# Will this change to a Trainium2 kernel pass its check?

The kernel runs 3 model parts in a row (starcoder3, gmlpb, pe) on the 8 cores of one Trainium2 chip. It is written with Tile and Bass and kept as a source tree under src/, which a build step joins into one file. The check builds it, runs it in the instruction-level simulator with the race detector on, and compares the outputs with a reference. The source before the change passes.

## The change

~~~diff
--- a/src/common/collect.py
+++ b/src/common/collect.py
@@ -3,7 +3,7 @@
 def shifted(k, count, shift, rows):
     return k.mem["wide"][0:count, 128 - shift : 128 - shift + rows]
 def add_parts(k, bank, received, rows, extra, between=lambda i: None):
-    psum = k.bank(bank)[0:rows, 0 : received[0].shape[-1]]
+    psum = k.bank(bank)[0:rows, :]
     pairs = [(picker(k, t, rows), part) for t, part in enumerate(received)] + extra
     for i, (w, m) in enumerate(pairs):
         between(i)
--- a/src/common/parts.py
+++ b/src/common/parts.py
@@ -10,7 +10,7 @@
         k = self.k
         bank = self.banks.take(k.PE)
         each = ready if isinstance(ready, list) else [ready] + [None] * len(pairs)
-        psum = k.bank(bank)[0 : out.shape[0], 0 : out.shape[1]]
+        psum = k.bank(bank)[0 : out.shape[0], :]
         for i, (w, m) in enumerate(pairs):
             k.PE.wait(each[i])
             product = k.pe.matmul(psum, w, m, start=i == 0, stop=i == len(pairs) - 1)
--- a/src/common/weave.py
+++ b/src/common/weave.py
@@ -1,5 +1,4 @@
 from src.common.order import section
-from src.common.setup import idle
 def weave(k, att, steps, heads, mixed_out, pieces, act_turns=lambda i: i % 3 == 2):
     mixed, n = {}, len(steps)
     for i in range(n + 2):
@@ -24,14 +23,12 @@
                 mixed[u] = att.out_credit[before.bank] = k.ACT.mark(k.act.copy(out, psum))
         yield i
     return mixed
-def run(k, name, att, banks, iterations, it, mix, before=None, after=None, spare=0):
+def run(k, name, att, banks, iterations, it, mix, before=None, after=None):
     with section(k, name):
         if before:
             before()
         for _ in range(iterations):
             next(it)
-        if spare:
-            idle(k, spare, banks)
         att.over(mix)
         banks.over(k)
         if after:
--- a/src/gmlpb/layer.py
+++ b/src/gmlpb/layer.py
@@ -64,6 +64,5 @@
         pe_layer.early_loads(k, "tables", "gm_zr01")
         rows.collect(k, 0, "gm_x")
         block(k, 1, lambda: k.mem["gm_x"][:], meet, lambda: k.rest.send(meet, range(2)))
-        pe_layer.early_loads(k, "repeated", "gm_zr11")
-    low.write()
+    return low
 
--- a/src/pe/attend.py
+++ b/src/pe/attend.py
@@ -8,7 +8,6 @@
 from src.pe.config import COLS, DIM, HEADS, P, TILES, TOKENS
 from src.pe.owned import scale
 OUT = BANKS["mixed"]
-EXTRA = 7
 def query_tile(k, t, head):
     m, dims, bank = k.mem, slice(DIM * head, DIM * head + DIM), OUT
     return Tile(
@@ -34,8 +33,8 @@
         if i == 2:
             scaled.append(scale(k, 0))
         t, one = divmod(i - HEADS - 2, HEADS)
-        if i >= EXTRA and extra:
-            others = [lambda mixed, one=extra.pop(0): one(banks)]
+        if extra and i >= 7:
+            others = [lambda mixed, work=extra.pop(0): work(banks)]
         else:
             others = [lambda mixed: idle(k, (5, 4, 3, 3, 2)[min(i, 4)], banks)]
         return ([lambda mixed: project(t, one, mixed)] if 0 <= t < TILES else []) + others
@@ -48,6 +47,12 @@
             for piece in pieces(i):
                 piece(mixed)
         yield
-    run_woven(k, "pe_att", att, banks, HEADS * TILES + 3, everything(), "pe_mix")
+    def early():
+        for name in weights.buffers:
+            k.ACT.mark(k.act.copy(m[name][:, 0:1], m["minus_half"][:, 0:1]))
+            k.DVE.mark(k.dve.tensor_copy(m[name][:, 1:2], m["minus_half"][:, 0:1]))
+        k.ACT.wait_own()
+        k.DVE.wait_own()
+    run_woven(k, "pe_att", att, banks, HEADS * TILES + 3, everything(), "pe_mix", early)
     assert COLS == HEADS and TOKENS == P * TILES
 
--- a/src/pe/config.py
+++ b/src/pe/config.py
@@ -7,5 +7,4 @@
 SCALE = 0.125
 UP_BLOCKS = HIDDEN // CORES // P
 COLS = WIDTH // 512
-QUARTER = WIDTH // 4
 
--- a/src/pe/layer.py
+++ b/src/pe/layer.py
@@ -6,7 +6,7 @@
 from src.common.setup import idle, table, warm
 from src.gmlpb import rows
 from src.pe import attend, enter, loads, mlp, owned, qkv
-from src.pe.config import COLS, QUARTER, TILES, WIDTH
+from src.pe.config import COLS, TILES
 def early_loads(k, name, behind):
     repeated = [("pe_scales", ("ls_a", "ls_m")), ("pe_bias", ("b_o", "b_down"))]
     what = {
@@ -25,17 +25,16 @@
 def gather(k, meet, name):
     for half in range(2):
         meet.gather_turned(k.mem[f"{name}{half}"][:], k.mem[f"{name}_own{half}"])
-def run(k):
+def run(k, before):
     m = k.mem
     y1 = Output(k, "y1", lambda t: m["gm_y"][16 * t : 16 * t + 16, :], 512, k.outs[1][:, :], range(4))
-    quarters = [m[f"pe_out{q}"] for q in range(WIDTH // QUARTER)]
-    y2 = LastOutput(k, quarters, lambda t, cols: m[f"pe_y{cols.start // QUARTER}"][16 * t : 16 * t + 16, :], k.outs[2], range(TILES))
+    halves = [m[f"pe_out{j}"] for j in range(COLS)]
+    y2 = LastOutput(k, halves, lambda t, cols: m[f"pe_y{cols.start // 512}"][16 * t : 16 * t + 16, :], k.outs[2], range(TILES))
     recv = [m[f"pe_recv{t}{j}"][:] for t in range(TILES) for j in range(COLS)]
     high = [k.rest.output(range(2))] + [k.rest.output(range(t, t + 1)) for t in range(2, 5)]
-    roots = [one.all[:] for one in (y1, *high)] + [one[:] for one in quarters]
+    roots = [one.all[:] for one in (y1, *high)] + [half[:] for half in halves]
     outs = [m[f"pe_h{i}"][:] for i in range(2)] + recv + [m[f"pe_h2{i}"][:] for i in range(2)] + roots
-    outs += [m[f"pe_mlp_recv{t}{q}"][:] for q in range(len(quarters)) for t in range(TILES)]
-    n = len(outs) - (TILES - 1) * len(quarters) + 2
+    n = len(outs) + len(recv) + 2
     rows.collect(k, 1, "gm_y")
     with meeting(k, outs + k.rest.buffers(range(2, 5)), n=n, phases=2, roots=len(roots)) as meet:
         k.rest.fill("pe_norm")
@@ -48,7 +47,8 @@
         k.rest.fill("pe_h")
         late_loads(k)
         k.rest.sums(5)
-        y1.write()
+        for one in (*before, y1):
+            one.write()
         qkv.run(k)
         table(k, ACT.Exp)
         k.rest.send(meet, range(4, 5))
@@ -63,7 +63,7 @@
         with section(k, "pe_mid"):
             sums, turns, spare = Ring([0, 1]), Ring([2, 3]), Ring([4])
             owned.collect_attention(k, sums)
-            idle(k, 8, spare)
+            idle(k, 12, spare)
             owned.norm(k, turns)
             sums.over(k)
             turns.over(k)
@@ -76,7 +76,7 @@
         for one in high[2:]:
             one.send(meet)
         owned.base(k, 1, lambda cols: m["pe_x4"][:, cols])
-        warm(k, 18, "pe_h2")
+        warm(k, 21, "pe_h2")
         for one in high[1:]:
             one.write()
         with section(k, "pe_mlp"):
@@ -85,13 +85,11 @@
             mlp.down(k, parts, ready)
             banks.over(k)
             parts.banks.over(k)
-        for q in range(len(quarters)):
-            meet.scatter_rows(*((m[f"pe_mlp_recv{t}{q}"][:], m[f"pe_mlp_part{t}{q}"][:]) for t in range(TILES)))
+        send_parts(k, meet, [(t, j) for j in range(COLS) for t in range(TILES)])
         warm(k, 6, "end")
-        for q in range(len(quarters)):
-            with section(k, f"pe_end{q}"):
-                received = [f"pe_mlp_recv{t}{q}" for t in range(TILES)]
-                k.over(owned.collect_piece(k, received, QUARTER * q, m[f"pe_y{q}"][:], Ring([q])), f"pe_y{q}")
-            y2.send(meet, q)
-            y2.write(q)
+        for j in range(COLS):
+            with section(k, f"pe_end{j}"):
+                k.over(owned.collect_piece(k, j, m[f"pe_y{j}"][:], Ring([j])), f"pe_y{j}")
+            y2.send(meet, j)
+            y2.write(j)
 
--- a/src/pe/mlp.py
+++ b/src/pe/mlp.py
@@ -1,6 +1,6 @@
 from src.common.kern import ACT
 from src.common.rows import by_tile, natural
-from src.pe.config import HALF, KT, P, QUARTER, TILES, TOKENS, UP_BLOCKS, WIDTH
+from src.pe.config import COLS, HALF, KT, P, TILES, TOKENS, UP_BLOCKS
 def up(k, banks):
     m, points, used = k.mem, [], [banks.take(k.PE) for _ in range(UP_BLOCKS)]
     for half in range(2):
@@ -19,9 +19,9 @@
     return points
 def down(k, parts, ready):
     m = k.mem
-    for q in range(WIDTH // QUARTER):
+    for j in range(COLS):
         for t in range(TILES):
-            name, cols = f"pe_mlp_part{t}{q}", slice(QUARTER * q, QUARTER * (q + 1))
+            cols = slice(512 * j, 512 * j + 512)
             pairs = [(m["pe_hid"][:, b, P * t : P * t + P], m["pe_wdown"][:, b, cols]) for b in range(UP_BLOCKS)]
-            parts.group(name, m[name][:], pairs, ready)
+            parts.group(f"pe_part{t}{j}", m[f"pe_part{t}{j}"][:], pairs, ready)
 
--- a/src/pe/owned.py
+++ b/src/pe/owned.py
@@ -18,18 +18,17 @@
     for b in range(w.shape[1]):
         point = k.DVE.mark(k.dve.tensor_tensor(w[:, b, :], w[:, b, :], k.mem["pe_scales"][:, which, :], OP.mult))
     return point
-def collect_piece(k, received, first, out, banks):
-    m, bank, parts = k.mem, banks.take(k.PE), [k.mem[name][:] for name in received]
-    psum, summed = add_parts(k, bank, parts, ROWS, [])
+def collect_piece(k, j, out, banks):
+    m, bank, cols = k.mem, banks.take(k.PE), slice(512 * j, 512 * j + 512)
+    psum, summed = add_parts(k, bank, [m[f"pe_recv{t}{j}"][:] for t in range(TILES)], ROWS, [])
     k.DVE.wait(summed)
-    cols = slice(first, first + parts[0].shape[-1])
     point = k.DVE.mark(k.dve.tensor_tensor(out, psum, m["pe_x4"][:, cols], OP.add))
     banks.free(point)
     return point
 def collect_attention(k, banks):
     for j in range(COLS):
         x4, stats = k.mem["pe_x4"][:, 512 * j : 512 * j + 512], k.mem["small"][0:ROWS, 12 + 6 * j : 18 + 6 * j]
-        collect_piece(k, [f"pe_recv{t}{j}" for t in range(TILES)], 512 * j, x4, banks)
+        collect_piece(k, j, x4, banks)
         k.DVE.wait_own()
         k.DVE.mark(k.dve.bn_stats(stats, x4))
 def norm(k, turns):
--- a/src/pe/plan.py
+++ b/src/pe/plan.py
@@ -1,5 +1,5 @@
 from src.common.kern import BF16, F32
-from src.pe.config import COLS, HALF, KT, QUARTER, ROWS, TILES, TOKENS, UP_BLOCKS, WIDTH
+from src.pe.config import COLS, HALF, KT, ROWS, TILES, TOKENS, UP_BLOCKS, WIDTH
 from src.starcoder3.plan import RA, RB, RC, RD, RE, RF, SLOT
 def place(k, places):
     at, s = k.mem.place, places["att"]
@@ -32,16 +32,13 @@
     at("pe_mix", [128, TOKENS], BF16, places["mix"], ("pe_att", "pe_att"))
     for t in range(TILES):
         for j in range(COLS):
-            at(f"pe_part{t}{j}", [128, 512], BF16, RA + 12800 + 2048 * t + 1024 * j, ("pe_att", "pe_mid"))
-            at(f"pe_recv{t}{j}", [128, 512], BF16, RA + 18944 + 2048 * t + 1024 * j, ("pe_in", "pe_mid"))
+            at(f"pe_part{t}{j}", [128, 512], BF16, RA + 12800 + 2048 * t + 1024 * j, ("pe_att", "pe_mlp"))
+            at(f"pe_recv{t}{j}", [128, 512], BF16, RA + 18944 + 2048 * t + 1024 * j, ("pe_in", "pe_mlp"))
     at("pe_x4", [ROWS, WIDTH], F32, RA + 25088, ("pe_in", "pe_mlp"))
     at("pe_n2", [ROWS, WIDTH], BF16, RD + 29696, ("pe_mid", "pe_mid"))
     at("pe_hid", [128, UP_BLOCKS, TOKENS], BF16, places["mix"] + 768, ("pe_mlp", "pe_mlp"))
-    for q in range(WIDTH // QUARTER):
-        at(f"pe_y{q}", [ROWS, QUARTER], BF16, RD + 31744 + 512 * q, ("pe_mlp", "end"))
-        at(f"pe_out{q}", [128, TILES, QUARTER], BF16, RB + SLOT + 1536 * q, ("pe_in", "end"))
-        for t in range(TILES):
-            at(f"pe_mlp_recv{t}{q}", [128, QUARTER], BF16, RB + 512 * (TILES * q + t), ("pe_in", "pe_mlp"))
-            at(f"pe_mlp_part{t}{q}", [128, QUARTER], BF16, RB + 3 * SLOT + 512 * (TILES * q + t), ("pe_mlp", "pe_mlp"))
+    for j in range(COLS):
+        at(f"pe_y{j}", [ROWS, 512], BF16, RD + 31744 + 1024 * j, ("pe_mlp", "end"))
+        at(f"pe_out{j}", [128, TILES, 512], BF16, RB + SLOT + 3072 * j, ("pe_in", "end"))
     assert COLS == 2
 
--- a/src/schedule.py
+++ b/src/schedule.py
@@ -25,6 +25,6 @@
     layer.queries(k)
     layer.attention(k)
     layer.mlp(k)
-    gm_layer.run(k)
-    pe_layer.run(k)
+    low = gm_layer.run(k)
+    pe_layer.run(k, [low])
 
--- a/src/starcoder3/attend.py
+++ b/src/starcoder3/attend.py
@@ -55,8 +55,8 @@
     def mixed_out(self, t):
         psum = self.k.bank(OUT)[:, 0 : P * HEADS].rearrange("q (h t) -> q h t", h=HEADS)
         return self.k.mem["sc_mix"][:, :, P * t : P * t + P], psum
-    def run(self, name, iterations, before=None, spare=0):
-        run_woven(self.k, name, self.att, self.banks, iterations, self.it, "sc_mix", before, self.over, spare)
+    def run(self, name, iterations, before=None):
+        run_woven(self.k, name, self.att, self.banks, iterations, self.it, "sc_mix", before, self.over)
 def send(k, meet, t, pieces=range(COLS)):
     cols = slice(512 * pieces.start, 512 * pieces.stop)
     meet.scatter_rows((k.mem[f"sc_recv{t}"][:, cols], k.mem[f"sc_part{t}"][:, cols]))
--- a/src/starcoder3/layer.py
+++ b/src/starcoder3/layer.py
@@ -48,9 +48,9 @@
     queries = q.Queries(k)
     m, woven = k.mem, attend.Woven(k, queries)
     outs = [m[f"sc_recv{t}"][:] for t in range(TILES)] + [m[f"sc_h2{c.name}{g}"][:] for c in CHUNKS for g in range(PIECES)]
-    woven.run("sc_att0", 5, lambda: queries.run(woven.att), spare=5)
+    woven.run("sc_att0", 5, lambda: queries.run(woven.att))
     with meeting(k, outs, n=len(outs) + 1, phases=3) as meet:
-        woven.run("sc_att0b", 3, spare=3)
+        woven.run("sc_att0b", 3)
         attend.send(k, meet, 0)
         woven.run("sc_att0c", 2)
         attend.send(k, meet, 1)
@@ -78,7 +78,7 @@
             parts.banks.over(k)
         k.stream.hold([f"sc_h2A{PIECES - 1}"])
         k.stream.send([loads.w_up(k, 3)])
-        warm(k, 6, "up")
+        warm(k, 5, "up")
         attend.send(k, meet, TILES - 1)
         meet.phase_over()
         k.stream.hold([f"sc_recv{TILES - 1}"])
~~~

## Review

The diff reuses pe_part and pe_recv tiles for the second scatter, drops early_loads of "repeated" in src/gmlpb/layer.py, and moves low.write() into src/pe/layer.py. Where does src/pe/layer.py define the tables that early_loads brings in, and how are n, outs and the scatters counted in run?

~~~text
$ cat -n src/pe/layer.py | sed -n '1,80p'
1	from src.common.exchange import meeting
2	from src.common.kern import ACT
3	from src.common.order import Ring, section
4	from src.common.parts import Parts
5	from src.common.root import LastOutput, Output
6	from src.common.setup import idle, table, warm
7	from src.gmlpb import rows
8	from src.pe import attend, enter, loads, mlp, owned, qkv
9	from src.pe.config import COLS, QUARTER, TILES, WIDTH
10	def early_loads(k, name, behind):
11	    repeated = [("pe_scales", ("ls_a", "ls_m")), ("pe_bias", ("b_o", "b_down"))]
12	    what = {
13	        "tables": lambda: [loads.tables(k)],
14	        "qkv": lambda: [loads.w_qkv(k)],
15	        "o": lambda: [loads.weights(k, "o")],
16	        "repeated": lambda: [loads.repeated(k, *one) for one in repeated],
17	    }
18	    k.stream.hold([behind])
19	    k.stream.send(what[name]())
20	def late_loads(k):
21	    k.stream.send([loads.weights(k, "down"), loads.weights(k, "up")])
22	def send_parts(k, meet, pieces):
23	    for t, j in pieces:
24	        meet.scatter_rows((k.mem[f"pe_recv{t}{j}"][:], k.mem[f"pe_part{t}{j}"][:]))
25	def gather(k, meet, name):
26	    for half in range(2):
27	        meet.gather_turned(k.mem[f"{name}{half}"][:], k.mem[f"{name}_own{half}"])
28	def run(k):
29	    m = k.mem
30	    y1 = Output(k, "y1", lambda t: m["gm_y"][16 * t : 16 * t + 16, :], 512, k.outs[1][:, :], range(4))
31	    quarters = [m[f"pe_out{q}"] for q in range(WIDTH // QUARTER)]
32	    y2 = LastOutput(k, quarters, lambda t, cols: m[f"pe_y{cols.start // QUARTER}"][16 * t : 16 * t + 16, :], k.outs[2], range(TILES))
33	    recv = [m[f"pe_recv{t}{j}"][:] for t in range(TILES) for j in range(COLS)]
34	    high = [k.rest.output(range(2))] + [k.rest.output(range(t, t + 1)) for t in range(2, 5)]
35	    roots = [one.all[:] for one in (y1, *high)] + [one[:] for one in quarters]
36	    outs = [m[f"pe_h{i}"][:] for i in range(2)] + recv + [m[f"pe_h2{i}"][:] for i in range(2)] + roots
37	    outs += [m[f"pe_mlp_recv{t}{q}"][:] for q in range(len(quarters)) for t in range(TILES)]
38	    n = len(outs) - (TILES - 1) * len(quarters) + 2
39	    rows.collect(k, 1, "gm_y")
40	    with meeting(k, outs + k.rest.buffers(range(2, 5)), n=n, phases=2, roots=len(roots)) as meet:
41	        k.rest.fill("pe_norm")
42	        enter.stats(k)
43	        enter.norm(k)
44	        gather(k, meet, "pe_h")
45	        owned.base(k, 0, lambda cols: m["gm_y"][0:48, :])
46	        k.rest.send(meet, range(2, 4))
47	        y1.send(meet)
48	        k.rest.fill("pe_h")
49	        late_loads(k)
50	        k.rest.sums(5)
51	        y1.write()
52	        qkv.run(k)
53	        table(k, ACT.Exp)
54	        k.rest.send(meet, range(4, 5))
55	        high[0].send(meet)
56	        attend.run(k, k.rest.pieces(3))
57	        send_parts(k, meet, [(t, j) for t in range(TILES) for j in range(COLS)])
58	        k.rest.sums(2)
59	        k.sends.hold([f"pe_recv{TILES - 1}{COLS - 1}"])
60	        high[1].send(meet)
61	        high[0].write()
62	        warm(k, 6, "pe_parts")
63	        with section(k, "pe_mid"):
64	            sums, turns, spare = Ring([0, 1]), Ring([2, 3]), Ring([4])
65	            owned.collect_attention(k, sums)
66	            idle(k, 8, spare)
67	            owned.norm(k, turns)
68	            sums.over(k)
69	            turns.over(k)
70	            spare.over(k)
71	        table(k, ACT.Gelu_apprx_tanh)
72	        gather(k, meet, "pe_h2")
73	        meet.phase_over()
74	        with section(k, "pe_scale"):
75	            owned.scale(k, 1)
76	        for one in high[2:]:
77	            one.send(meet)
78	        owned.base(k, 1, lambda cols: m["pe_x4"][:, cols])
79	        warm(k, 18, "pe_h2")
80	        for one in high[1:]:
~~~

Lines 10-19 show that "repeated" loads pe_scales and pe_bias when the key is asked for; the other early_loads callers were not in those lines. The diff removes one such call from src/gmlpb/layer.py. Which lines of src/ call early_loads, load the repeated tables, or read pe_scales and pe_bias?

~~~text
$ grep -rnE 'early_loads|repeated|pe_scales|pe_bias|ls_a|b_down|\blow\b|minus_half|add_parts\(|collect_piece\(|spare=|QUARTER|gm_zr11' src
src/starcoder3/down.py:7:    at, part, cols = P * (t - chunk.first), "high" if j else "low", slice(512 * max(0, j - 1), 512 * max(1, j))
src/starcoder3/down.py:15:    for some in [[pair] for pair in pairs] if which == "low" else [pairs]:
src/starcoder3/down.py:21:    psum, summed = add_parts(k, bank, received, rows, residual)
src/starcoder3/down.py:35:    psum, summed = add_parts(k, bank, received, rows, [])
src/starcoder3/layer.py:51:    woven.run("sc_att0", 5, lambda: queries.run(woven.att), spare=5)
src/starcoder3/layer.py:53:        woven.run("sc_att0b", 3, spare=3)
src/starcoder3/layer.py:60:        woven.extra = [lambda mixed, j=j: residual.collect_piece(k, A, j, woven.banks) for j in range(COLS)]
src/starcoder3/layer.py:85:        k.stream.send([loads.w_down(k, b, "low") for b in range(UP_BLOCKS)] + [gm_loads.positions(k, b) for b in range(2)])
src/starcoder3/layer.py:87:        residual.add_bias(k, A, "b_down")
src/starcoder3/layer.py:95:        residual.add_bias(k, B, "b_down")
src/starcoder3/layer.py:104:            residual.collect_piece(k, B, j, sums)
src/starcoder3/layer.py:111:        parts = Parts(k, Ring(BANKS["low"]))
src/starcoder3/layer.py:119:        down.send(k, meet, "low", A.tiles)
src/starcoder3/layer.py:127:        down.send(k, meet, "low", range(B.first, TILES - 1))
src/starcoder3/loads.py:34:    cols = {"low": slice(0, 512), "high": slice(512, WIDTH)}[part]
src/starcoder3/attend.py:58:    def run(self, name, iterations, before=None, spare=0):
src/starcoder3/residual.py:10:def collect_piece(k, chunk, j, banks):
src/starcoder3/residual.py:13:    psum, summed = add_parts(k, bank, [m[f"sc_recv{t}"][:, cols] for t in chunk.tiles], rows, [])
src/pe/owned.py:10:        bias = m["pe_bias"][:, which, :]
src/pe/owned.py:11:        k.DVE.mark(k.dve.tensor_tensor(bias, bias, m["pe_scales"][0:ROWS, which, :], OP.mult))
src/pe/owned.py:15:            k.DVE.mark(k.dve.tensor_tensor(m["pe_x4"][:, cols], before(cols), m["pe_bias"][:, which, cols], OP.add))
src/pe/owned.py:19:        point = k.DVE.mark(k.dve.tensor_tensor(w[:, b, :], w[:, b, :], k.mem["pe_scales"][:, which, :], OP.mult))
src/pe/owned.py:21:def collect_piece(k, received, first, out, banks):
src/pe/owned.py:23:    psum, summed = add_parts(k, bank, parts, ROWS, [])
src/pe/owned.py:32:        collect_piece(k, [f"pe_recv{t}{j}" for t in range(TILES)], 512 * j, x4, banks)
src/pe/config.py:10:QUARTER = WIDTH // 4
src/pe/layer.py:9:from src.pe.config import COLS, QUARTER, TILES, WIDTH
src/pe/layer.py:10:def early_loads(k, name, behind):
src/pe/layer.py:11:    repeated = [("pe_scales", ("ls_a", "ls_m")), ("pe_bias", ("b_o", "b_down"))]
src/pe/layer.py:16:        "repeated": lambda: [loads.repeated(k, *one) for one in repeated],
src/pe/layer.py:31:    quarters = [m[f"pe_out{q}"] for q in range(WIDTH // QUARTER)]
src/pe/layer.py:32:    y2 = LastOutput(k, quarters, lambda t, cols: m[f"pe_y{cols.start // QUARTER}"][16 * t : 16 * t + 16, :], k.outs[2], range(TILES))
src/pe/layer.py:94:                k.over(owned.collect_piece(k, received, QUARTER * q, m[f"pe_y{q}"][:], Ring([q])), f"pe_y{q}")
src/pe/mlp.py:3:from src.pe.config import HALF, KT, P, QUARTER, TILES, TOKENS, UP_BLOCKS, WIDTH
src/pe/mlp.py:22:    for q in range(WIDTH // QUARTER):
src/pe/mlp.py:24:            name, cols = f"pe_mlp_part{t}{q}", slice(QUARTER * q, QUARTER * (q + 1))
src/pe/plan.py:2:from src.pe.config import COLS, HALF, KT, QUARTER, ROWS, TILES, TOKENS, UP_BLOCKS, WIDTH
src/pe/plan.py:10:    at("pe_scales", [128, 2, WIDTH], BF16, RC + 3 * SLOT + 1024, ("pe_in", "pe_mlp"))
src/pe/plan.py:11:    at("pe_bias", [ROWS, 2, WIDTH], BF16, RC + SLOT + 1024, ("pe_in", "pe_mlp"))
src/pe/plan.py:40:    for q in range(WIDTH // QUARTER):
(68 lines in all)
~~~

The list stopped at 40 of 68 lines: src/pe/owned.py:10-19 reads pe_scales and pe_bias, placed at src/pe/plan.py:10-11, but the callers in src/gmlpb/ were cut off. In src/gmlpb/layer.py, which the diff edits, does another early_loads of "repeated" remain, behind what, and what does low hold?

~~~text
$ cat -n src/gmlpb/layer.py | sed -n '1,70p'
1	from src.common.exchange import meeting
2	from src.common.order import section
3	from src.common.root import Output
4	from src.common.setup import turn_vectors, warm
5	from src.gmlpb import features, loads, positions, rows
6	from src.gmlpb.config import ROWS, TILES
7	from src.pe import enter
8	from src.pe import layer as pe_layer
9	from src.pe.config import SCALE
10	from src.starcoder3 import down
11	def vectors(k):
12	    with section(k, "gm_vectors"):
13	        turn_vectors(k, 1, 5, scaled=[("pe_b_q", SCALE)])
14	def late_weights(k, g):
15	    (a0, b0), (a1, b1) = (loads.w_out(k, b) for b in range(2))
16	    some = ([], [a0], [b0, b1], [a1])[g]
17	    if g == 3:
18	        k.stream.hold(["sc_low_recv3"])
19	    if some:
20	        k.stream.send(some)
21	def buffers(k, b):
22	    m = k.mem
23	    return [m[f"gm_{name}"][:] for name in (f"h{b}0", f"h{b}1", f"allstats{b}", f"zr{b}0", f"zr{b}1")]
24	def block(k, b, x, meet, late):
25	    m = k.mem
26	    rows.stats(k, b, x)
27	    k.rest.fill("gm_norm")
28	    rows.turn(k, b, x)
29	    for half in range(2):
30	        meet.gather(m[f"gm_h{b}{half}"][:], m[f"gm_h_own{half}"][:], "R q b t -> S q b R t")
31	    if b == 0:
32	        down.send(k, meet, "low", range(TILES, TILES + 1))
33	    rows.add_bias(k, b, x)
34	    positions.constants(k, b)
35	    k.rest.fill("gm_h")
36	    features.gates(k, b)
37	    stats, all_ = m["gm_stats"][:].rearrange("p t s -> p (t s)"), m[f"gm_allstats{b}"][:]
38	    meet.gather(all_.rearrange("p c t s -> p c (t s)"), stats, "R p f -> S p R f")
39	    if b:
40	        late()
41	    features.values(k, b)
42	    pe_layer.early_loads(k, ("qkv", "o")[b], f"gm_allstats{b}")
43	    if b == 0:
44	        down.last_low_rows(k, 3)
45	        late()
46	    if b:
47	        enter.tables(k)
48	        k.rest.fill("gm_stats1")
49	    else:
50	        for half in range(2):
51	            positions.transpose(k, 1, half)
52	            k.rest.fill(f"gm_stats0{half}")
53	    warm(k, 2, f"mix{b}", bank=3)
54	    features.mix(k, b)
55	    features.send(k, b, meet)
56	    k.rest.fill(f"gm_parts{b}")
57	def run(k):
58	    rows_ = lambda t: k.mem["sc_y0" if t < TILES else "sc_y0_last"][16 * t : 16 * t + 16, :]
59	    low = Output(k, "y0_low", rows_, 512, k.outs[0][:, 0:512], range(TILES + 1))
60	    outs = buffers(k, 0) + buffers(k, 1) + [k.mem[f"sc_low_recv{TILES}"][:]] + k.rest.buffers(range(2)) + [low.all[:]]
61	    with meeting(k, outs, n=len(outs) - 1, phases=2, roots=1) as meet:
62	        block(k, 0, lambda: k.mem["sc_y0"][0:ROWS, :], meet, lambda: low.send(meet))
63	        meet.phase_over()
64	        pe_layer.early_loads(k, "tables", "gm_zr01")
65	        rows.collect(k, 0, "gm_x")
66	        block(k, 1, lambda: k.mem["gm_x"][:], meet, lambda: k.rest.send(meet, range(2)))
67	        pe_layer.early_loads(k, "repeated", "gm_zr11")
68	    low.write()
~~~

Lines 64 and 67 call early_loads for "tables" and "repeated", and line 42 for "qkv" or "o"; line 42 also sits in block. The diff deletes line 67, so owned.py:10-19 may read unwritten bytes. Does any other line of src/ ask for "repeated" or define and call a repeated loader?

~~~text
$ grep -rnE 'early_loads|repeated|pe_scales|pe_bias|pe_wide_|"ls_|phase_over\(|add_parts\(|\.group\(' src
src/starcoder3/down.py:10:        parts.group(f"sc_low_part{t}", m[f"sc_low_part{t}"][:], pairs)
src/starcoder3/down.py:12:        parts.group(f"sc_high_part{t}", m[f"sc_high_part{t}"][:, 512 * (j - 1) : 512 * j], pairs)
src/starcoder3/down.py:21:    psum, summed = add_parts(k, bank, received, rows, residual)
src/starcoder3/down.py:35:    psum, summed = add_parts(k, bank, received, rows, [])
src/starcoder3/layer.py:57:        meet.phase_over()
src/starcoder3/layer.py:83:        meet.phase_over()
src/starcoder3/layer.py:113:            down.group(k, parts, t, 0)
src/starcoder3/rest.py:19:                down.group(k, parts, g // PIECES, 1 + g % PIECES)
src/starcoder3/attend.py:27:    parts.group(f"sc_part{t}", m[f"sc_part{t}"][:, cols], pairs, ready)
src/starcoder3/residual.py:13:    psum, summed = add_parts(k, bank, [m[f"sc_recv{t}"][:, cols] for t in chunk.tiles], rows, [])
src/pe/owned.py:10:        bias = m["pe_bias"][:, which, :]
src/pe/owned.py:11:        k.DVE.mark(k.dve.tensor_tensor(bias, bias, m["pe_scales"][0:ROWS, which, :], OP.mult))
src/pe/owned.py:15:            k.DVE.mark(k.dve.tensor_tensor(m["pe_x4"][:, cols], before(cols), m["pe_bias"][:, which, cols], OP.add))
src/pe/owned.py:19:        point = k.DVE.mark(k.dve.tensor_tensor(w[:, b, :], w[:, b, :], k.mem["pe_scales"][:, which, :], OP.mult))
src/pe/owned.py:23:    psum, summed = add_parts(k, bank, parts, ROWS, [])
src/pe/layer.py:10:def early_loads(k, name, behind):
src/pe/layer.py:11:    repeated = [("pe_scales", ("ls_a", "ls_m")), ("pe_bias", ("b_o", "b_down"))]
src/pe/layer.py:16:        "repeated": lambda: [loads.repeated(k, *one) for one in repeated],
src/pe/layer.py:73:        meet.phase_over()
src/pe/mlp.py:26:            parts.group(name, m[name][:], pairs, ready)
src/pe/plan.py:10:    at("pe_scales", [128, 2, WIDTH], BF16, RC + 3 * SLOT + 1024, ("pe_in", "pe_mlp"))
src/pe/plan.py:11:    at("pe_bias", [ROWS, 2, WIDTH], BF16, RC + SLOT + 1024, ("pe_in", "pe_mlp"))
src/pe/loads.py:4:def repeated(k, name, sources):
src/pe/attend.py:32:        parts.group(f"pe_part{t}{j}", m[f"pe_part{t}{j}"][:], pairs, [[mixed[t], scaled]])
src/common/collect.py:5:def add_parts(k, bank, received, rows, extra, between=lambda i: None):
src/common/exchange.py:35:    def phase_over(self):
src/common/exchange.py:55:        one.phase_over()
src/gmlpb/layer.py:42:    pe_layer.early_loads(k, ("qkv", "o")[b], f"gm_allstats{b}")
src/gmlpb/layer.py:63:        meet.phase_over()
src/gmlpb/layer.py:64:        pe_layer.early_loads(k, "tables", "gm_zr01")
src/gmlpb/layer.py:67:        pe_layer.early_loads(k, "repeated", "gm_zr11")
~~~

The 31-line list is complete: gmlpb/layer.py:67, deleted by the diff, is the only line asking for "repeated", and layer.py:16 the only caller of loads.py:4. Hazard one is thus reads of unloaded pe_scales and pe_bias. In src/pe/owned.py, does anything wait on or fetch a load record before those reads?

~~~text
$ cat -n src/pe/owned.py | sed -n '1,50p'
1	from src.common.collect import add_parts
2	from src.common.flip import turn_rows
3	from src.common.kern import OP
4	from src.common.order import section
5	from src.common.norm_rows import aggregate, center_scale
6	from src.pe.config import COLS, HALF, ROWS, TILES
7	def base(k, which, before):
8	    m = k.mem
9	    with section(k, f"pe_base{which}"):
10	        bias = m["pe_bias"][:, which, :]
11	        k.DVE.mark(k.dve.tensor_tensor(bias, bias, m["pe_scales"][0:ROWS, which, :], OP.mult))
12	        k.DVE.wait_own()
13	        for j in range(COLS):
14	            cols = slice(512 * j, 512 * j + 512)
15	            k.DVE.mark(k.dve.tensor_tensor(m["pe_x4"][:, cols], before(cols), m["pe_bias"][:, which, cols], OP.add))
16	def scale(k, which):
17	    w = k.mem[("pe_wo", "pe_wdown")[which]]
18	    for b in range(w.shape[1]):
19	        point = k.DVE.mark(k.dve.tensor_tensor(w[:, b, :], w[:, b, :], k.mem["pe_scales"][:, which, :], OP.mult))
20	    return point
21	def collect_piece(k, received, first, out, banks):
22	    m, bank, parts = k.mem, banks.take(k.PE), [k.mem[name][:] for name in received]
23	    psum, summed = add_parts(k, bank, parts, ROWS, [])
24	    k.DVE.wait(summed)
25	    cols = slice(first, first + parts[0].shape[-1])
26	    point = k.DVE.mark(k.dve.tensor_tensor(out, psum, m["pe_x4"][:, cols], OP.add))
27	    banks.free(point)
28	    return point
29	def collect_attention(k, banks):
30	    for j in range(COLS):
31	        x4, stats = k.mem["pe_x4"][:, 512 * j : 512 * j + 512], k.mem["small"][0:ROWS, 12 + 6 * j : 18 + 6 * j]
32	        collect_piece(k, [f"pe_recv{t}{j}" for t in range(TILES)], 512 * j, x4, banks)
33	        k.DVE.wait_own()
34	        k.DVE.mark(k.dve.bn_stats(stats, x4))
35	def norm(k, turns):
36	    m, small = k.mem, k.mem["small"]
37	    mv = small[:, 50:52]
38	    half = [lambda name, i=i: m[name][:, 512 * i : 512 * i + 512] for i in range(2)]
39	    rstd = aggregate(k, small[0:ROWS, 12:24].rearrange("p (n s) -> p n s", s=6), mv[0:ROWS, :])
40	    scaled = [center_scale(k, half[i]("pe_n2"), half[i]("pe_x4"), mv, rstd) for i in range(2)]
41	    for g in range(2):
42	        own, blocks = m[f"pe_h2_own{g}"][:], range(HALF * g, HALF * g + HALF)
43	        gain, bias = (k.vec.columns(name)[:, HALF * g : HALF * g + HALF] for name in ("pe_g_m", "pe_b_m"))
44	        block = lambda b: m["pe_n2"][:, 128 * b : 128 * b + 128]
45	        k.over(turn_rows(k, own, block, blocks, scaled[g], gain, bias, turns, m["turn_temp"]), f"pe_h2_own{g}")
~~~

The same complete list named src/pe/loads.py:4 as the loader of pe_scales and pe_bias, with the plan at src/pe/plan.py:10-11. Does repeated use a queue or semaphore, and what does it return?

~~~text
$ cat -n src/pe/loads.py | sed -n '1,45p'
1	from src.pe.config import P, WIDTH
2	def vectors(k):
3	    return [("pe_" + name, "pe_" + name) for name in ("g_a", "b_a", "g_m", "b_m", "b_q", "b_k", "b_v", "b_up")]
4	def repeated(k, name, sources):
5	    out, pairs = k.mem[name], []
6	    for i, source in enumerate(sources):
7	        pairs.append((out[:, i, :], k.ins["pe_" + source][:].unsqueeze(0).to_broadcast([out.shape[0], WIDTH])))
8	    return name, pairs
9	def tiles(dram):
10	    return dram.rearrange("(k p) f -> p k f", p=P)
11	def w_qkv(k):
12	    out = k.mem["pe_wqkv"]
13	    return "pe_wqkv", [(out[:, :, P * i : P * i + P], tiles(k.ins[f"pe_w_{name}"])) for i, name in enumerate("qkv")]
14	def weights(k, name):
15	    return f"pe_w{name}", [(k.mem[f"pe_w{name}"][:], tiles(k.ins[f"pe_w_{name}"]))]
16	def tables(k):
17	    out = k.mem["pe_rot_raw"]
18	    return "pe_rot_raw", [(out[:, i], k.ins["pe_" + n].rearrange("(i p) d -> p i d", p=P)) for i, n in enumerate(("cos", "sin"))]
~~~

loads.py:4-8 only builds name and pairs; owned.py:8-19 carries no wait on a load of its own before reading pe_scales and pe_bias, so what guards them sits in mem, section or stream. Where are place, mem, section, hold and send defined in src/common?

~~~text
$ grep -rnE 'class |def (place|__getitem__|section|hold|send|over|open|phase_over|meeting|repeated|idle|buffers|mark|wait_own)|tile\(|release|assert|memset' src/common
src/common/parts.py:1:class Parts:
src/common/kern.py:9:class Engine:
src/common/kern.py:20:class Kern:
src/common/kern.py:41:    def over(self, points, *names):
src/common/arena.py:19:class Placed:
src/common/arena.py:22:    def __getitem__(self, key):
src/common/arena.py:25:class Arena:
src/common/arena.py:31:    def place(self, name, shape, dtype, offset, life):
src/common/arena.py:33:        assert offset % 32 == 0 and offset + size <= SLAB, (name, offset, size)
src/common/arena.py:36:            assert apart, f"{name} {offset, size, life} meets {other} {at, length, lives}"
src/common/arena.py:40:    def __getitem__(self, name):
src/common/stream.py:1:class Stream:
src/common/stream.py:6:    def hold(self, names):
src/common/stream.py:13:    def send(self, loads, **how):
src/common/stream.py:14:        assert len(loads) <= len(self.ring)
src/common/order.py:2:class Line:
src/common/order.py:6:    def mark(self, instruction):
src/common/order.py:16:    def wait_own(self):
src/common/order.py:18:class Ring:
src/common/order.py:28:    def over(self, k):
src/common/order.py:33:def section(k, name):
src/common/order.py:41:        assert not unnamed, f"{unnamed} not named in the section: Tile would wait for everything"
src/common/setup.py:7:def place(k, offset):
src/common/setup.py:23:        k.POOL.mark(k.pool.memset(k.mem["minus_half"][:], -0.5))
src/common/setup.py:27:        k.pool.memset(m["ones"][:], 1.0)
src/common/setup.py:28:        k.pool.memset(m["vec_rows1"][:], 0.0)
src/common/setup.py:48:def idle(k, n, banks):
src/common/rows.py:5:def own_tile(k, dram, t):
src/common/rows.py:10:def by_tile(flat):
src/common/root.py:2:class Output:
src/common/root.py:6:    def send(self, meet):
src/common/root.py:12:class LastOutput:
src/common/root.py:15:    def send(self, meet, i):
src/common/consts.py:4:    k.POOL.mark(k.pool.memset(out, value))
src/common/consts.py:24:    k.POOL.mark(k.pool.memset(out, 0.0))
src/common/rope.py:2:class Rotation:
src/common/vectors.py:2:class Vectors:
src/common/vectors.py:10:            assert first + n <= 128
src/common/vectors.py:24:        assert self.used[page] <= 128
src/common/attention.py:4:class Tile:
(46 lines in all)
~~~

The grep pointed to src/common/arena.py:19-40, where Arena.place takes a life and asserts that two tensors stand apart, and to stream.py and order.py. In arena.py, are bytes compared by life alone, and does a read of pe_scales need a recorded write?

~~~text
$ cat -n src/common/arena.py | sed -n '1,60p'
1	import math
2	from concourse import mybir
3	from src.stages import WHEN
4	SLAB = 207 * 1024
5	BANKS = {
6	    "scores": (0, 1),
7	    "turned": (2, 3),
8	    "mixed": 4,
9	    "beside": (5, 6, 7),
10	    "first_norm": (0, 1, 2, 3),
11	    "queries": (2, 3, 4, 5, 6, 7),
12	    "turn_a": (1, 2, 3),
13	    "hidden": (0, 1, 2, 3, 4, 5),
14	    "sums_b": (6, 7),
15	    "turn_b": (0, 1, 6, 7),
16	    "low": (4, 5, 6),
17	    "rest": (6, 7),
18	}
19	class Placed:
20	    def __init__(self, name, handle, touch):
21	        self.name, self.handle, self.touch, self.shape = name, handle, touch, handle.shape
22	    def __getitem__(self, key):
23	        self.touch(self.name, self.handle)
24	        return self.handle[key]
25	class Arena:
26	    def __init__(self, nc, touch):
27	        self.nc, self.touch = nc, touch
28	        self.base = -(-nc.sbuf_base // 32) * 32
29	        nc.alloc_sbuf_tensor("arena", [128, SLAB], mybir.dt.uint8)
30	        self.placed, self.tensors = [], {}
31	    def place(self, name, shape, dtype, offset, life):
32	        size, life = math.prod(shape[1:]) * mybir.dt.size(dtype), (WHEN[life[0]], WHEN[life[1]])
33	        assert offset % 32 == 0 and offset + size <= SLAB, (name, offset, size)
34	        for other, at, length, lives in self.placed:
35	            apart = at + length <= offset or offset + size <= at or lives[1] < life[0] or life[1] < lives[0]
36	            assert apart, f"{name} {offset, size, life} meets {other} {at, length, lives}"
37	        self.placed.append((name, offset, size, life))
38	        handle = self.nc.alloc_sbuf_tensor_at(name, list(shape), dtype, offset=self.base + offset)
39	        self.tensors[name] = Placed(name, handle, self.touch)
40	    def __getitem__(self, name):
41	        return self.tensors[name]
~~~

Arena.place, lines 31-39, compares offsets, sizes and lives and asserts disjointness; lines 40-41 fetch a tensor whether or not it was written. Hazard two: the diff lengthens pe_part and pe_recv to pe_mlp. In src/pe/plan.py, which pe tiles share RA bytes 12800 to 25088 in that span, and who stands beside pe_scales and pe_bias?

~~~text
$ cat -n src/pe/plan.py | sed -n '1,50p'
1	from src.common.kern import BF16, F32
2	from src.pe.config import COLS, HALF, KT, QUARTER, ROWS, TILES, TOKENS, UP_BLOCKS, WIDTH
3	from src.starcoder3.plan import RA, RB, RC, RD, RE, RF, SLOT
4	def place(k, places):
5	    at, s = k.mem.place, places["att"]
6	    at("pe_wqkv", [128, KT, 384], BF16, RC, ("gm_1", "pe_in"))
7	    at("pe_wo", [128, 1, WIDTH], BF16, RC + 2 * SLOT, ("gm_1", "pe_att"))
8	    at("pe_wup", [128, KT, 512], BF16, RE + 8192, ("pe_in", "pe_mlp"))
9	    at("pe_wdown", [128, UP_BLOCKS, WIDTH], BF16, RF, ("pe_in", "pe_mlp"))
10	    at("pe_scales", [128, 2, WIDTH], BF16, RC + 3 * SLOT + 1024, ("pe_in", "pe_mlp"))
11	    at("pe_bias", [ROWS, 2, WIDTH], BF16, RC + SLOT + 1024, ("pe_in", "pe_mlp"))
12	    at("pe_rot_raw", [128, 2, TILES, 32], BF16, RC + 2 * SLOT + 4096, ("gm_1", "pe_in"))
13	    at("pe_rot_wide", [128, 2, TILES, 128], BF16, RC + 2 * SLOT + 4480, ("gm_1", "pe_in"))
14	    at("pe_cos", [128, TOKENS], BF16, RC + 4 * SLOT, ("gm_1", "pe_in"))
15	    at("pe_sin", [128, TOKENS], BF16, RC + 4 * SLOT + 1024, ("gm_1", "pe_in"))
16	    at("pe_n", [ROWS, 512], BF16, places["h2own"], ("pe_in", "pe_in"))
17	    for i in range(2):
18	        at(f"pe_h_own{i}", [128, HALF, ROWS], BF16, places["h2own"] + 1024 + 384 * i, ("pe_in", "pe_in"))
19	        at(f"pe_h2_own{i}", [128, HALF, ROWS], BF16, places["h2own"] + 1792 + 384 * i, ("pe_mid", "pe_mid"))
20	        at(f"pe_h{i}", [128, 8, HALF, ROWS], BF16, RA + 3072 * i, ("pe_in", "pe_in"))
21	        at(f"pe_h2{i}", [128, 8, HALF, ROWS], BF16, RA + 6144 + 3072 * i, ("pe_in", "pe_mlp"))
22	    at("pe_q", [128, TOKENS], BF16, s, ("pe_in", "pe_att"))
23	    at("pe_k", [128, TOKENS], BF16, s + 768, ("pe_in", "pe_att"))
24	    at("pe_v", [128, TILES, 128], BF16, s + 1536, ("pe_in", "pe_att"))
25	    for i in range(3):
26	        at(f"pe_raw{i}", [128, TOKENS], BF16, s + 7680 + 768 * i, ("pe_in", "pe_in"))
27	        at(f"pe_p{i}", [128, TOKENS], BF16, s + 7680 + 768 * i, ("pe_att", "pe_att"))
28	        at(f"pe_pT{i}", [128, TOKENS], BF16, s + 9984 + 768 * i, ("pe_att", "pe_att"))
29	    for i in range(4):
30	        turn = s + 9984 + 768 * i if i < 3 else places["mix"] + 768
31	        at(f"pe_turn{i}", [128, TOKENS], BF16, turn, ("pe_in", "pe_in"))
32	    at("pe_mix", [128, TOKENS], BF16, places["mix"], ("pe_att", "pe_att"))
33	    for t in range(TILES):
34	        for j in range(COLS):
35	            at(f"pe_part{t}{j}", [128, 512], BF16, RA + 12800 + 2048 * t + 1024 * j, ("pe_att", "pe_mid"))
36	            at(f"pe_recv{t}{j}", [128, 512], BF16, RA + 18944 + 2048 * t + 1024 * j, ("pe_in", "pe_mid"))
37	    at("pe_x4", [ROWS, WIDTH], F32, RA + 25088, ("pe_in", "pe_mlp"))
38	    at("pe_n2", [ROWS, WIDTH], BF16, RD + 29696, ("pe_mid", "pe_mid"))
39	    at("pe_hid", [128, UP_BLOCKS, TOKENS], BF16, places["mix"] + 768, ("pe_mlp", "pe_mlp"))
40	    for q in range(WIDTH // QUARTER):
41	        at(f"pe_y{q}", [ROWS, QUARTER], BF16, RD + 31744 + 512 * q, ("pe_mlp", "end"))
42	        at(f"pe_out{q}", [128, TILES, QUARTER], BF16, RB + SLOT + 1536 * q, ("pe_in", "end"))
43	        for t in range(TILES):
44	            at(f"pe_mlp_recv{t}{q}", [128, QUARTER], BF16, RB + 512 * (TILES * q + t), ("pe_in", "pe_mlp"))
45	            at(f"pe_mlp_part{t}{q}", [128, QUARTER], BF16, RB + 3 * SLOT + 512 * (TILES * q + t), ("pe_mlp", "pe_mlp"))
46	    assert COLS == 2
~~~

Lines 10-11 and 35-37 show pe_part at RA+12800 to 18944, pe_recv to 25088 and pe_x4 from 25088, apart among pe tiles; pe_scales and pe_bias sit in RC slots from pe_in. Which tensors of other stages share the RA and RC addresses, and until which stage, with what SLOT and WHEN?

~~~text
$ grep -rnE '\b(RA|RC)\b.*\(|^ *(RA|RB|RC|SLOT).*=|WHEN|"gm_1", "pe|STAGES|"pe_mid"' src
src/stages.py:1:STAGES = """start sc_ln1 sc_kv sc_q sc_att sc_collectA sc_upA sc_upB gm_0 gm_1
src/stages.py:3:WHEN = {name: i for i, name in enumerate(STAGES)}
src/starcoder3/plan.py:3:SLOT = 6144
src/starcoder3/plan.py:4:RA, RB, RC, RD, RE, RF, S = 0, 31232, 61952, 92672, 129536, 147968, 166400
src/starcoder3/plan.py:19:        at(f"sc_h2A{g}", [128, 8, PIECE, A.rows], BF16, RA + 3200 * g, ("sc_collectA", "sc_upA"))
src/starcoder3/plan.py:20:        at(f"sc_h2B{g}", [128, 8, PIECE, B.rows], BF16, RA + 12800 + 4608 * g, ("sc_collectA", "sc_upB"))
src/starcoder3/plan.py:30:        at(f"sc_recv{t}", [128, WIDTH], BF16, RC + SLOT * t, ("sc_att", "sc_collectA"))
src/starcoder3/plan.py:32:        at(f"sc_low_recv{t}", [128, 512], BF16, RC + SLOT * t, ("sc_upA", "gm_0"))
src/starcoder3/plan.py:37:    at("sc_affine_raw", [4 * PIECES, P * PIECE], BF16, RC + 4 * SLOT + 1280, ("start", "sc_ln1"))
src/starcoder3/plan.py:54:    at("sc_x_0", [ROWS, WIDTH // 2], BF16, RC, ("start", "sc_ln1"))
src/starcoder3/plan.py:56:    at("sc_temp1", [128, PIECE * B.rows], F32, RC + 4 * SLOT + 3072, ("start", "sc_ln1"))
src/starcoder3/plan.py:57:    at("sc_n", [ROWS, WIDTH], BF16, RC + SLOT, ("start", "sc_ln1"))
src/starcoder3/plan.py:62:        at(f"sc_h1A{g}", [128, 8, PIECE, A.rows], BF16, RA + 3200 * g, ("start", "sc_q"))
src/starcoder3/plan.py:63:        at(f"sc_h1B{g}", [128, 8, PIECE, B.rows], BF16, RA + 12800 + 4608 * g, ("start", "sc_att"))
src/starcoder3/plan.py:64:    at("sc_v_own", [128, 2, ROWS], BF16, RC + 2 * SLOT + 3840, ("start", "sc_kv"))
src/starcoder3/plan.py:65:    at("sc_k_dup", [128, 8, ROWS], BF16, RC + 2 * SLOT + 4352, ("start", "sc_kv"))
src/starcoder3/plan.py:66:    at("sc_v_dup", [ROWS, 8, 128], BF16, RC + 3 * SLOT, ("start", "sc_kv"))
src/starcoder3/plan.py:67:    at("sc_rot_raw", [128, 2, TILES, 64], BF16, RC + 3 * SLOT + 2048, ("start", "sc_ln1"))
src/starcoder3/plan.py:68:    at("vec_rows0", [128, 128], BF16, RC + 3 * SLOT + 4608, ("start", "sc_q"))
src/pe/layer.py:63:        with section(k, "pe_mid"):
src/pe/plan.py:6:    at("pe_wqkv", [128, KT, 384], BF16, RC, ("gm_1", "pe_in"))
src/pe/plan.py:7:    at("pe_wo", [128, 1, WIDTH], BF16, RC + 2 * SLOT, ("gm_1", "pe_att"))
src/pe/plan.py:10:    at("pe_scales", [128, 2, WIDTH], BF16, RC + 3 * SLOT + 1024, ("pe_in", "pe_mlp"))
src/pe/plan.py:11:    at("pe_bias", [ROWS, 2, WIDTH], BF16, RC + SLOT + 1024, ("pe_in", "pe_mlp"))
src/pe/plan.py:12:    at("pe_rot_raw", [128, 2, TILES, 32], BF16, RC + 2 * SLOT + 4096, ("gm_1", "pe_in"))
src/pe/plan.py:13:    at("pe_rot_wide", [128, 2, TILES, 128], BF16, RC + 2 * SLOT + 4480, ("gm_1", "pe_in"))
src/pe/plan.py:14:    at("pe_cos", [128, TOKENS], BF16, RC + 4 * SLOT, ("gm_1", "pe_in"))
src/pe/plan.py:15:    at("pe_sin", [128, TOKENS], BF16, RC + 4 * SLOT + 1024, ("gm_1", "pe_in"))
src/pe/plan.py:19:        at(f"pe_h2_own{i}", [128, HALF, ROWS], BF16, places["h2own"] + 1792 + 384 * i, ("pe_mid", "pe_mid"))
src/pe/plan.py:20:        at(f"pe_h{i}", [128, 8, HALF, ROWS], BF16, RA + 3072 * i, ("pe_in", "pe_in"))
src/pe/plan.py:21:        at(f"pe_h2{i}", [128, 8, HALF, ROWS], BF16, RA + 6144 + 3072 * i, ("pe_in", "pe_mlp"))
src/pe/plan.py:35:            at(f"pe_part{t}{j}", [128, 512], BF16, RA + 12800 + 2048 * t + 1024 * j, ("pe_att", "pe_mid"))
src/pe/plan.py:36:            at(f"pe_recv{t}{j}", [128, 512], BF16, RA + 18944 + 2048 * t + 1024 * j, ("pe_in", "pe_mid"))
src/pe/plan.py:37:    at("pe_x4", [ROWS, WIDTH], F32, RA + 25088, ("pe_in", "pe_mlp"))
src/pe/plan.py:38:    at("pe_n2", [ROWS, WIDTH], BF16, RD + 29696, ("pe_mid", "pe_mid"))
src/common/arena.py:3:from src.stages import WHEN
src/common/arena.py:32:        size, life = math.prod(shape[1:]) * mybir.dt.size(dtype), (WHEN[life[0]], WHEN[life[1]])
src/common/attention.py:3:SLOTS = 6
src/gmlpb/plan.py:8:        slot, wide, small = RC + SLOT * b + 1024, RC + SLOT * (2 + b) + 1024, RC + SLOT * 4 + 1024
~~~

src/gmlpb/plan.py:8 uses RC + SLOT * b + 1024 and RC + SLOT * (2 + b) + 1024, which at b = 1 equal the pe_bias and pe_scales addresses of pe/plan.py:10-11; no line showed RA users in pe_mid or pe_mlp outside pe/plan.py. Which gm tensors lie there, with which dtype and last stage?

~~~text
$ cat -n src/gmlpb/plan.py | sed -n '1,50p'
1	from src.common.kern import BF16, F32
2	from src.gmlpb.config import CORES, KT, OWN, P, ROWS, TILES, WIDE
3	from src.starcoder3.plan import RA, RB, RC, RD, SLOT
4	def place(k, places):
5	    at, end = k.mem.place, places["end"]
6	    for b in range(2):
7	        last = f"gm_{b}"
8	        slot, wide, small = RC + SLOT * b + 1024, RC + SLOT * (2 + b) + 1024, RC + SLOT * 4 + 1024
9	        at(f"gm_wg{b}", [128, KT, OWN], BF16, slot, ("sc_upA", last))
10	        at(f"gm_wv{b}", [128, KT, WIDE], BF16, slot + 1536, ("sc_upA", last))
11	        at(f"gm_wouta{b}", [128, CORES, 512], BF16, RD + (10240, 27648)[b], ("gm_0", last))
12	        at(f"gm_woutb{b}", [128, CORES // 2, 512], BF16, RD + (18432, 22528)[b], ("gm_0", last))
13	        at(f"gm_wposT{b}", [128, TILES, 512], BF16, wide, ("sc_upA", last))
14	        at(f"gm_c{b}1", [128, 512], BF16, wide + 4096, ("sc_upA", last))
15	        at(f"gm_c{b}0", [128, 512], BF16, small + 1024 * b, ("sc_upA", last))
16	        at(f"gm_wpos{b}", [128, TILES, 512], BF16, RB + SLOT * (3 + b) + 1024, ("sc_upA", "sc_upB"))
17	        at(f"gm_bpos{b}", [P, 512], BF16, RB + SLOT * (3 + b) + 5120, ("sc_upA", "sc_upB"))
18	    for b in range(2):
19	        at(f"gm_bg{b}", [1, OWN], BF16, end + 1024 + 384 * b, ("start", "gm_1"))
20	        at(f"gm_bo{b}", [ROWS, 512], BF16, places["bias0"] + 1024 * b, ("sc_upA", "gm_1"))
21	        at(f"gm_wperm{b}", [128, TILES, 512], BF16, RB + SLOT * (0 if b == 0 else 2) + 1024, ("sc_upA", "sc_upB"))
22	        at(f"gm_bp{b}", [P, 512], BF16, small + 2048 + 1024 * b, ("sc_upA", "gm_1"))
23	    low, high = RA, RA + 12800
24	    for half in range(2):
25	        at(f"gm_h0{half}", [128, KT // 2, 8, ROWS], BF16, low + 2048 * half, ("gm_0", "gm_1"))
26	        at(f"gm_h1{half}", [128, KT // 2, 8, ROWS], BF16, high + 7680 + 2048 * half, ("gm_0", "gm_1"))
27	        at(f"gm_h_own{half}", [128, KT // 2, ROWS], BF16, high + 3072 + 256 * half, ("gm_0", "gm_1"))
28	        at(f"gm_n{half}", [128, 2, WIDE], BF16, low + 5632 + 1024 * half, ("gm_0", "gm_1"))
29	        at(f"gm_u{half}", [128, 512], BF16, low + 7680 + 1024 * half, ("gm_0", "gm_1"))
30	        at(f"gm_z{half}", [128, 512], BF16, low + 9728 + 1024 * half, ("gm_0", "gm_1"))
31	    at("gm_v", [128, TILES, OWN], BF16, low + 4096, ("gm_0", "gm_1"))
32	    at("gm_stats", [128, TILES, 6], F32, low + 11776, ("gm_0", "gm_1"))
33	    for b in range(2):
34	        at(f"gm_allstats{b}", [128, 8, TILES, 6], F32, (low + 11872, high + 3584)[b], ("gm_0", "gm_1"))
35	        at(f"gm_zr{b}0", [128, CORES, ROWS], BF16, high + 4608 + 1024 * b, ("gm_0", "gm_1"))
36	        at(f"gm_zr{b}1", [128, CORES + 1, ROWS], BF16, high + (11776, 13824)[b], ("gm_0", "gm_1"))
37	    at("gm_x", [ROWS, 512], F32, high, ("gm_0", "gm_1"))
38	    at("gm_rows_n", [ROWS, 512], BF16, high + 2048, ("gm_0", "gm_1"))
39	    at("gm_y", [ROWS, 512], BF16, high + 16384, ("gm_1", "end"))
40	    at("turn_temp", [128, KT * ROWS], F32, high + 17408, ("gm_0", "end"))
~~~

Lines 8-14 show gm_wposT1 at the pe_scales address and gm_wg1 with gm_wv1 at the pe_bias address, filled for gm_1, so old weights would remain there. owned.py:11 and 19 read them through other handles. Does the library name a check for reads of unwritten or foreign bytes, before or at simulation?

~~~text
$ grep -rnE '[Uu]ninit|[Uu]nwritten|[Ss]tale|never written|not written|another tensor|before (it|being) (is )?written|[Ww]as written by' lib/concourse
(library or docs, not printed)
~~~

The library list showed a check_uninitialized_reads setting, on by default, at lib/concourse/timeline_sim.py:176; whether it catches bytes left by another handle was not shown. pe_scales and pe_bias have lost their one load. Open: reuse of pe_part and pe_recv, count n, full-bank psum widths. Does the check report the old weights as a bad read?

## Verdict

1. The change deletes src/gmlpb/layer.py:67, early_loads(k, "repeated", "gm_zr11"). The complete grep shows it as the only request for that key; src/pe/layer.py:16 is the only caller of loads.repeated at src/pe/loads.py:4. No hunk adds another.
2. Before, that load filled pe_scales and pe_bias. Now owned.base, called at src/pe/layer.py:45, still reads both at src/pe/owned.py:11, and owned.scale reads pe_scales at line 19.
3. Nothing refuses this in the arena: src/common/arena.py:31-41 compares offsets and lives and returns a tensor whether written or not.
4. The bytes belong to others. src/gmlpb/plan.py:8-13 with b = 1 puts gm_wposT1 at RC + SLOT * 3 + 1024, the start of pe_scales, and gm_wg1 at RC + SLOT + 1024, the start of pe_bias (src/pe/plan.py:10-11). Their lives end at gm_1.
5. The longer lives of pe_part and pe_recv stay apart from pe_h2 and pe_x4 in src/pe/plan.py:20-37: pe_h2 ends at RA + 12288, pe_part begins at RA + 12800, pe_recv ends at RA + 25088, where pe_x4 begins.
6. Open: the order of the second scatter into pe_recv and of the rewrite of pe_part, the count n, and the width of psum in other callers; all likely sound.
7. The missing load weighs most. It likely comes out as a bad read of another tensor's bytes; wrong values would follow if the simulator did not track them.

Forecast: bad read.

## The check

~~~text
tile_stack_starcoder3_gmlpb_pe.py: 50 modules, 2040 lines
E   concourse.bass_interp.WorkerFailure: Worker process crashed during simulation: 1 (exit code 1), 2 (exit code 1), 3 (exit code 1), 4 (exit code 1), 5 (exit code 1), 6 (exit code 1), 7 (exit code 1), 8 (exit code 1)
E   Worker 1 raised RuntimeError: Attempt to read data for sbuf tensor timed_kernel/pe_bias_321 (id: 232) accessed memory that's potentially conflicting with
E     - timed_kernel/gm_wg1_275 (debug: Some(OpDebugInfo(OpDebugInfoData { op_name: None, tensorizer_id: None, filename: Some("tile_stack_starcoder3_gmlpb_pe.py"), lineno: Some(45), bass_funcname: Some("common_arena__Arena.place"), kernel_name: Some("test_tile_stack_starcoder3_gmlpb_pe:timed_kernel"), 
E     - timed_kernel/gm_wv1_276 (debug: Some(OpDebugInfo(OpDebugInfoData { op_name: None, tensorizer_id: None, filename: Some("tile_stack_starcoder3_gmlpb_pe.py"), lineno: Some(45), bass_funcname: Some("common_arena__Arena.place"), kernel_name: Some("test_tile_stack_starcoder3_gmlpb_pe:timed_kernel"), 
E    [len(self.mem_ids) = 281]
E   caused by RuntimeError: in instruction I-4583: OpDebugInfo(OpDebugInfoData { op_name: None, tensorizer_id: None, filename: Some("tile_stack_starcoder3_gmlpb_pe.py"), lineno: Some(117), bass_funcname: Some("common_kern__Engine.__getattr__.<locals>.call"), kernel_name: Some("test_tile_stack_starcoder3_gmlpb_pe:timed_kernel"), 
E   (The other workers' errors are in this exception's `raised`, and on stderr.)
1 failed
~~~

## Finding the cause

The output answers the earlier question: the read of pe_bias in instruction I-4583 met bytes of gm_wg1 and gm_wv1, so the missing load is the fault. The change also moves low.write, which already stood after the gm meeting, into src/pe/layer.py, just before y1.write. Where is the y0_low buffer placed, and with what last stage?

~~~text
$ grep -rnE 'y0_low|y1_all|"y1"|low|_all"|sc_y0' src
src/starcoder3/down.py:7:    at, part, cols = P * (t - chunk.first), "high" if j else "low", slice(512 * max(0, j - 1), 512 * max(1, j))
src/starcoder3/down.py:10:        parts.group(f"sc_low_part{t}", m[f"sc_low_part{t}"][:], pairs)
src/starcoder3/down.py:15:    for some in [[pair] for pair in pairs] if which == "low" else [pairs]:
src/starcoder3/down.py:17:def low_rows(k, bank):
src/starcoder3/down.py:19:    received = [m[f"sc_low_recv{t}"][:] for t in range(TILES - 1)]
src/starcoder3/down.py:23:    return k.DVE.mark(k.dve.tensor_copy(m["sc_y0"][:], psum))
src/starcoder3/down.py:24:def last_low_rows(k, bank):
src/starcoder3/down.py:26:    with section(k, "sc_low_last"):
src/starcoder3/down.py:28:        k.pe.matmul(psum, picker(k, TILES - 1, ROWS), m[f"sc_low_recv{TILES - 1}"][:], start=True, stop=False)
src/starcoder3/down.py:30:        k.DVE.mark(k.dve.tensor_copy(m["sc_y0_last"][first:ROWS, :], psum[first:ROWS, :]))
src/starcoder3/layer.py:85:        k.stream.send([loads.w_down(k, b, "low") for b in range(UP_BLOCKS)] + [gm_loads.positions(k, b) for b in range(2)])
src/starcoder3/layer.py:109:def low_columns(k, tiles):
src/starcoder3/layer.py:110:    with section(k, f"sc_low{tiles[0]}"):
src/starcoder3/layer.py:111:        parts = Parts(k, Ring(BANKS["low"]))
src/starcoder3/layer.py:117:    with meeting(k, [m[f"sc_low_recv{t}"][:] for t in range(TILES - 1)], phases=1) as meet:
src/starcoder3/layer.py:118:        low_columns(k, A.tiles)
src/starcoder3/layer.py:119:        down.send(k, meet, "low", A.tiles)
src/starcoder3/layer.py:126:        low_columns(k, range(B.first, TILES - 1))
src/starcoder3/layer.py:127:        down.send(k, meet, "low", range(B.first, TILES - 1))
src/starcoder3/layer.py:129:        k.rest.fill("low0")
src/starcoder3/layer.py:130:        low_columns(k, range(TILES - 1, TILES))
src/starcoder3/layer.py:133:        k.rest.fill("low1")
src/starcoder3/layer.py:134:    with section(k, "sc_low"):
src/starcoder3/layer.py:135:        k.over(down.low_rows(k, 3), 3, "sc_y0")
src/starcoder3/plan.py:31:        at(f"sc_low_part{t}", [128, 512], BF16, RB + SLOT * t, ("sc_upB", "gm_0"))
src/starcoder3/plan.py:32:        at(f"sc_low_recv{t}", [128, 512], BF16, RC + SLOT * t, ("sc_upA", "gm_0"))
src/starcoder3/plan.py:38:    at("sc_y0", [16 * (TILES - 1), 512], BF16, places["end"], ("gm_0", "end"))
src/starcoder3/plan.py:39:    at("sc_y0_last", [ROWS, 512], BF16, places["mix"] + 2560, ("gm_0", "gm_1"))
src/starcoder3/plan.py:51:        at(f"sc_wdlow{b}", [128, 512], BF16, base + SLOT * (b % 3), (first, "gm_0"))
src/starcoder3/loads.py:34:    cols = {"low": slice(0, 512), "high": slice(512, WIDTH)}[part]
src/pe/layer.py:30:    y1 = Output(k, "y1", lambda t: m["gm_y"][16 * t : 16 * t + 16, :], 512, k.outs[1][:, :], range(4))
src/schedule.py:19:GAPS = {"low0": 1, "low1": 1, "gm_norm": 2, "gm_h": 3, "gm_stats00": 1, "gm_stats01": 1, "gm_stats1": 2}
src/schedule.py:28:    low = gm_layer.run(k)
src/schedule.py:29:    pe_layer.run(k, [low])
src/common/arena.py:16:    "low": (4, 5, 6),
src/common/stream.py:10:            self.engine.keepalive_nop([self.engine.lower_ap(x) for x in tensors])
src/common/weave.py:6:        for following in ([steps[0]] if i == 0 else []) + steps[i + 1 : i + 2]:
src/common/weave.py:7:            att.begin(following)
src/gmlpb/layer.py:18:        k.stream.hold(["sc_low_recv3"])
src/gmlpb/layer.py:32:        down.send(k, meet, "low", range(TILES, TILES + 1))
(54 lines in all)
~~~

Stream is what loses or gains the repeated loads, and of its ring only the assert at src/common/stream.py:14 had been printed. In src/common/stream.py, what do hold and send wait for?

~~~text
$ cat -n src/common/stream.py | sed -n '1,40p'
1	class Stream:
2	    def __init__(self, k, name, engine, depth):
3	        self.k, self.name, self.engine, self.turn = k, name, engine, 0
4	        self.held = k.tc.alloc_semaphore(f"{name}_held")
5	        self.ring = [k.tc.alloc_semaphore(f"{name}{i}") for i in range(depth)]
6	    def hold(self, names):
7	        done = {}
8	        with self.k.tc.tile_critical(name=f"{self.name}_hold{self.turn}", done=done):
9	            tensors = [self.k.mem[x][:] for x in names]
10	            self.engine.keepalive_nop([self.engine.lower_ap(x) for x in tensors])
11	            self.engine.nop().then_inc(self.held, 1)
12	            done[(self.held, 1)] = tensors
13	    def send(self, loads, **how):
14	        assert len(loads) <= len(self.ring)
15	        done = {}
16	        with self.k.tc.tile_critical(name=f"{self.name}_{self.turn}", done=done):
17	            for name, dmas, *sources in loads:
18	                sem = self.ring[self.turn % len(self.ring)]
19	                self.turn += 1
20	                for out, in_ in dmas:
21	                    self.engine.dma_start(out=out, in_=in_, **how).then_inc(sem, 16)
22	                done[(sem, 16 * len(dmas))] = [self.k.mem[x][:] for x in (name, *sources)]
~~~

src/common/root.py holds Output and LastOutput by the earlier grep, and the change defers low.write to src/pe/layer.py. On which queue does write run?

~~~text
$ cat -n src/common/root.py | sed -n '1,40p'
1	from src.common.kern import BF16
2	class Output:
3	    def __init__(self, k, name, rows, width, out, tiles):
4	        self.k, self.rows, self.out, self.tiles = k, rows, out, tiles
5	        self.all = k.nc.dram_tensor(name, [len(tiles), 8, 16, width], BF16)
6	    def send(self, meet):
7	        pieces = [(lambda r, i=i: self.all[i, r], self.rows(t)) for i, t in enumerate(self.tiles)]
8	        meet.to_root(self.all[:], pieces)
9	    def write(self):
10	        rows = self.all[:].rearrange("t r p f -> (t r p) f")
11	        self.k.sp.dma_start(out=self.out, in_=rows, cond=self.k.pid == 0)
12	class LastOutput:
13	    def __init__(self, k, buffers, rows, out, tiles):
14	        self.k, self.buffers, self.rows, self.out, self.tiles = k, buffers, rows, out, tiles
15	    def send(self, meet, i):
16	        buffer, width = self.buffers[i], self.buffers[i].shape[-1]
17	        cols = slice(width * i, width * i + width)
18	        pieces = [(lambda r, t=t: buffer[16 * r : 16 * r + 16, t, :], self.rows(t, cols)) for t in self.tiles]
19	        meet.to_root(buffer[:], pieces)
20	    def write(self, i):
21	        buffer, width = self.buffers[i], self.buffers[i].shape[-1]
22	        out = self.out.rearrange("(t q) f -> q t f", q=128)[:, :, width * i : width * i + width]
23	        self.k.sp.dma_start(out=out, in_=buffer[:], cond=self.k.pid == 0)
~~~

The first lines gave no stage for y0_low; root.py:5 shows it is a DRAM tensor and lines 9-11 write it from the sp queue, so the deferral is separate. stream.py:6-22 holds on a tensor and then issues loads with ring semaphores. Is restoring the held repeated loads enough for the check to pass?

The message names a read of pe_bias, in instruction I-4583, whose bytes were last written through gm_wg1 and gm_wv1. src/gmlpb/plan.py:8-10 with b = 1 puts those two at RC + SLOT + 1024 and RC + SLOT + 2560; src/pe/plan.py:11 starts pe_bias at RC + SLOT + 1024, with a later life. The weights of gm_1 stay there until a load replaces them. The deleted line of src/gmlpb/layer.py, early_loads(k, "repeated", "gm_zr11"), was the only request for the loads that fill pe_scales and pe_bias; src/pe/layer.py:16 merely defines them. owned.base, src/pe/owned.py:10-11, then multiplied pe_bias by pe_scales with neither loaded, and the read found the old weights.

~~~diff
--- a/src/gmlpb/layer.py
+++ b/src/gmlpb/layer.py
@@ -64,5 +64,6 @@
         pe_layer.early_loads(k, "tables", "gm_zr01")
         rows.collect(k, 0, "gm_x")
         block(k, 1, lambda: k.mem["gm_x"][:], meet, lambda: k.rest.send(meet, range(2)))
+        pe_layer.early_loads(k, "repeated", "gm_zr11")
     return low
 
~~~

The build likely succeeds and the read of pe_bias finds its own bytes, as does pe_scales. The check likely passes; what could still fail is the reuse of pe_recv and pe_part by the second scatter, whose order no printed line has settled.

~~~text
tile_stack_starcoder3_gmlpb_pe.py: 50 modules, 2041 lines
Relative error of output 0 in the simulator: 5.286e-03
Relative error of output 1 in the simulator: 7.751e-03
Relative error of output 2 in the simulator: 8.249e-03
1 passed
~~~

## Why

The change deletes early_loads(k, "repeated", "gm_zr11") from src/gmlpb/layer.py, the one line of src/ that asked for the loads of pe_scales and pe_bias. owned.base in src/pe/owned.py still multiplies pe_bias by pe_scales. With b = 1, src/gmlpb/plan.py:8-10 places gm_wg1 and gm_wv1 from RC + SLOT + 1024, where src/pe/plan.py:11 starts pe_bias. Worker 1 raised at a read of pe_bias that met bytes of those two tensors. Restoring that one line, with the rest of the change kept, passed, which isolates the missing load. The printed message names pe_bias; it does not show what a read of pe_scales would have met. In these runs, pe_bias read without its load met the weights placed there before it; with the load held behind gm_zr11 the check passed.

Read before the verdict: src/pe/layer.py:1-80, src/gmlpb/layer.py:1-70, src/pe/owned.py:1-50, src/pe/loads.py:1-45, src/common/arena.py:1-60, src/pe/plan.py:1-50, src/gmlpb/plan.py:1-50.
